# Will this change to a Trainium2 kernel pass its check?

The kernel runs 3 model parts in a row (sana, mpt1b, qwenmoe) on the 8 cores of one Trainium2 chip. It is written with Tile and Bass and kept as a source tree under src/, which a build step joins into one file. The check builds it, runs it in the instruction-level simulator with the race detector on, and compares the outputs with a reference. The source before the change passes.

## The change

~~~diff
--- /dev/null
+++ b/src/common/late_mean.py
@@ -0,0 +1,21 @@
+from src.common import norm
+from src.common.base import ALU, BF16, F32, P
+def column_loads(kn, name, parts):
+    kts = max(first + src.shape[1] for _, first, src in parts)
+    t = kn.keep(name, [P, kts], BF16)
+    return t, [(t[0:rows, first : first + src.shape[1]], src) for rows, first, src in parts]
+def times(kn, out, vec, rows, weights, engine):
+    ps = kn.psum("aux", list(out.shape), F32)
+    last = len(rows) - 1
+    for k, n in enumerate(rows):
+        v = vec[0:n, k : k + 1].to_broadcast([n, P])
+        kn.nc.tensor.matmul(ps[:], lhsT=v, rhs=weights[k][0:n], start=k == 0, stop=k == last)
+    kn.evac.copy(out, ps[:], engine)
+def moments(kn, key, s, eps):
+    mv, r = kn.keep("late_mv", [P, 2], F32, slot=(key, s)), kn.keep("m_rstd", [P, 1], F32, slot=(key, s))
+    norm.gathered_into(kn, mv[:], (key, s))
+    norm.rstd(kn, r[:], mv[:, 1:2], eps)
+    return mv[:, 0:1], r[:]
+def without_mean(kn, out, acc, mean, sums):
+    kn.nc.vector.scalar_tensor_tensor(out=out, in0=sums, scalar=mean, in1=acc, op0=ALU.mult, op1=ALU.subtract, reverse1=True)
+
--- a/src/common/norm.py
+++ b/src/common/norm.py
@@ -15,4 +15,6 @@
     kn.nc.gpsimd.tensor_tensor(out=out, in0=out, in1=kn.const.half[0 : out.shape[0], :], op=ALU.pow)
 def gathered(kn, key, n=P):
     return moments(kn, kn["stats"][0:n, kn.stat_slot(key)].rearrange("p r c -> p (r c)"), n)
+def gathered_into(kn, out, key):
+    kn.nc.vector.bn_aggr(out=out, in_=kn["stats"][:, kn.stat_slot(key)].rearrange("p r c -> p (r c)"))
 
--- a/src/main.py
+++ b/src/main.py
@@ -13,7 +13,7 @@
     cols, rows = (None, AXES), (AXES, None)
     spec = {f"{layer}_w_{w}": cols for layer in ("mpt1b", "qwenmoe") for w in "qkv"}
     spec |= {"sana_w_mup": cols, "sana_b_mup": (AXES,), "mpt1b_w_o": cols, "mpt1b_w_up": cols, "mpt1b_w_down": rows, "qwenmoe_w_o": rows}
-    spec |= {v: (AXES,) for v in ("mpt1b_g_a", "mpt1b_g_m", "mpt1b_slope", "qwenmoe_g_a", "qwenmoe_b_q", "qwenmoe_b_k", "qwenmoe_b_v")}
+    spec |= {v: (AXES,) for v in ("mpt1b_g_m", "mpt1b_slope", "qwenmoe_g_a", "qwenmoe_b_q", "qwenmoe_b_k", "qwenmoe_b_v")}
     return spec | {f"qwenmoe_{c}_past": (None, AXES, None, None) for c in "kv"}
 def tile_stack_sana_mpt1b_qwenmoe_kernel(tc, ins, outs):
     with ExitStack() as stack:
--- a/src/memory.py
+++ b/src/memory.py
@@ -11,7 +11,7 @@
     "r2": 32768,
     "r3": 24576,
     "r4": 8192,
-    "con": 3712,
+    "con": 3872,
     "a": 8192,
     "b": 11264,
     "c": 10560,
--- a/src/mpt1b/norms.py
+++ b/src/mpt1b/norms.py
@@ -1,11 +1,14 @@
-from src.common import norm
+import concourse.bass as bass
+from src.common import late_mean, norm
 from src.common.base import ALU, BF16, F32, P
 from src.common.columns import send, turn
 from src.common.rows import spread
-from src.mpt1b.config import COLS, EPS
+from src.mpt1b.config import COLS, EPS, KT
 def gain_loads(kn):
     g = kn.keep("gains", [P, 3, COLS], BF16)
-    return [(g, [spread(g[:, i, :], kn.ins[v][:]) for i, v in enumerate(("mpt1b_g_a", "mpt1b_g_m", "qwenmoe_g_a"))])]
+    own = kn.ins["mpt1b_g_a"][bass.ds(kn.pid * COLS, COLS)], kn.ins["mpt1b_g_m"][:], kn.ins["qwenmoe_g_a"][:]
+    column = kn.ins["mpt1b_g_a"][:].rearrange("(p k) -> p k", k=KT)
+    return [(g, [spread(g[:, i, :], v) for i, v in enumerate(own)]), late_mean.column_loads(kn, "g_a_col", [(P, 0, column)])]
 def center(kn, key, s, x, gain):
     mv, h = norm.gathered(kn, (key, s)), kn.tile("m_rows", [P, COLS], BF16)
     kn.nc.vector.scalar_tensor_tensor(out=h[:], in0=x, scalar=mv[:, 0:1], in1=kn["gains"][:, gain, :], op0=ALU.subtract, op1=ALU.mult)
@@ -15,7 +18,9 @@
 def send_normal(kn, key, s, h):
     send(kn, (key, s), kn["g1"][:, s], turn(kn, h, "m_cols", 2, "act", ways=2), spread=16)
 def first(kn, s):
-    return center(kn, "x3", s, kn["x3"][:, s, 0:COLS], 0)
+    h = kn.tile("m_rows", [P, COLS], BF16)
+    kn.nc.vector.tensor_tensor(out=h[:], in0=kn["x3"][:, s, 0:COLS], in1=kn["gains"][:, 0, :], op=ALU.mult)
+    return h
 def second(kn, s):
     return center(kn, "m_x2", s, kn["m_x2", s][:], 1)
 
--- a/src/mpt1b/plan.py
+++ b/src/mpt1b/plan.py
@@ -6,6 +6,7 @@
     "m_hid": ("b", 0, 2), "m_hid_t": ("b", 4096, 2), "m_part": ("r4", 0, 2),
     "m_x2": ("c", 0, 1), "y1": ("b", 9728, 3), "m_rows": ("kt", 4096, 2), "m_cols": ("kt", 5120, 5),
     "slope": ("con", 1952, 1), "slope_row": ("con", 1984, 1), "place": ("con", 2496, 1),
-    "m_max": ("con", 3264, 4), "m_sum": ("con", 3392, 4), "m_rstd": ("con", 3520, 6), "gains": ("d", 1152, 1),
+    "m_max": ("con", 3264, 4), "m_sum": ("con", 3392, 4), "m_rstd": ("d", 576, 10), "late_mv": ("con", 3520, 6), "g_a_col": ("con", 3840, 1),
+    "qkv_g": ("a", 1024, 1), "m_free": ("a", 4096, 2), "gains": ("d", 1152, 1),
 }
 
--- a/src/mpt1b/qkv.py
+++ b/src/mpt1b/qkv.py
@@ -1,7 +1,7 @@
-from src.common import transpose
+from src.common import late_mean, transpose
 from src.common.base import ALU, BF16, F32, P
 from src.common.matmul import accumulate
-from src.mpt1b.config import COLS, HEADS, KT, SCALE, SLOTS
+from src.mpt1b.config import COLS, EPS, HEADS, KT, SCALE, SLOTS
 def prepare(kn):
     kn.keep("m_v", [P, SLOTS, COLS], BF16)
     kn.keep("m_kt", [P, HEADS, SLOTS * P], BF16)
@@ -15,11 +15,19 @@
     return accumulate(kn, [kn["g1"][:, s, k, :] for k in ks], outs, first=ks[0] == 0, last=ks[-1] == KT - 1)
 def finish(kn, s, accs):
     kn.kept["event", "m_qkv", s] = multiply(kn, s, accs, range(KT // 2, KT))
-    r, qk = kn["m_rstd", ("x3", s)][:], kn.tile("m_qk", [P, 2 * COLS], BF16)
-    kn.nc.vector.tensor_scalar(out=qk[:, 0:COLS], in0=accs[0][:], scalar1=r, scalar2=SCALE, op0=ALU.mult, op1=ALU.mult)
-    kn.evac.scale(qk[:, COLS:], accs[1][:], r, "act")
-    kn.evac.scale(kn["m_v"][:, s, :], accs[2][:], r, "act")
+    mean, r = late_mean.moments(kn, "x3", s, EPS)
+    qk, rq = kn.tile("m_qk", [P, 2 * COLS], BF16), kn.tile("rstd", [P, 1], F32)
+    kn.nc.vector.tensor_scalar(out=rq[:], in0=r, scalar1=SCALE, scalar2=None, op0=ALU.mult)
+    outs = (qk[:, 0:COLS], rq[:]), (qk[:, COLS:], r), (kn["m_v"][:, s, :], r)
+    for i, (out, by) in enumerate(outs):
+        t = kn.tile("m_free", [P, COLS], F32)
+        late_mean.without_mean(kn, t[:], accs[i][:], mean, kn["qkv_g"][:, i, :])
+        kn.evac.scale(out, t[:], by, "act")
     return qk
+def sums(kn):
+    out = kn.keep("qkv_g", [P, 3, COLS], F32)
+    for i, n in enumerate("qkv"):
+        late_mean.times(kn, out[:, i, :], kn["g_a_col"], [P] * KT, kn[f"mpt1b_{n}"], "act")
 def turn_qk(kn, s, qk):
     ps = transpose.blocks(kn, qk, 4)
     qt = kn.keep("m_qt", [P, HEADS, P], BF16, slot=s)
--- a/src/sana/plan.py
+++ b/src/sana/plan.py
@@ -7,6 +7,7 @@
     "sana_qt": ("b", 5120, 2), "state": ("b", 6656, 1), "key_sum": ("b", 7424, 1), "den": ("b", 7456, 2), "scaled": ("kt", 7680, 1),
     "xn": ("c", 0, 2), "res": ("c", 0, 1), "x3": ("c", 4480, 1),
     "rows0": ("c", 6720, 1), "rows1": ("c", 7488, 1), "rows2": ("c", 8256, 1), "rows3": ("c", 9024, 1), "rows4": ("c", 9792, 1),
-    "mix3": ("a", 0, 1), "by_core": ("b", 8640, 1), "keep_last": ("b", 8672, 1), "sana_g_m": ("d", 0, 1), "sana_b_m": ("d", 576, 1), "x_own": ("kt", 0, 1), "b_o": ("kt", 2240, 1),
+    "mix3": ("a", 0, 1), "by_core": ("b", 8640, 1), "keep_last": ("b", 8672, 1), "sana_g_m": ("d", 0, 1), "g_m_col": ("con", 3712, 1), "b_m_col": ("con", 3776, 1),
+    "up_g": ("kt", 13952, 1), "up_b": ("kt", 15072, 1), "x_own": ("kt", 0, 1), "b_o": ("kt", 2240, 1),
 }
 
--- a/src/sana/up.py
+++ b/src/sana/up.py
@@ -1,4 +1,4 @@
-from src.common import norm
+from src.common import late_mean
 from src.common.base import ACTF, ALU, BF16, F32, P
 from src.common.columns import send, turn
 from src.common.rows import spread_own
@@ -6,25 +6,31 @@
 from src.sana.config import COLS, EPS, HID_P
 from src.sana.project import project
 def vector_loads(kn):
-    out = []
+    g = kn.keep("sana_g_m", [P, COLS], BF16)
+    out = [(g, spread_own(kn, g, kn.ins["sana_g_m"]))]
     for key in ("g_m", "b_m"):
-        t = kn.keep(f"sana_{key}", [P, COLS], BF16)
-        out.append((t, spread_own(kn, t, kn.ins[f"sana_{key}"])))
+        v = kn.ins[f"sana_{key}"]
+        main, tail = v[0:2048].rearrange("(p k) -> p k", k=16), v[2048:].rearrange("(q a) -> q a", a=2)
+        out.append(late_mean.column_loads(kn, f"{key}_col", [(P, 0, main), (96, 16, tail)]))
     return out
-def second_norm(kn, s):
-    dve, x2 = kn.nc.vector, kn["res", s][:]
-    mv, r = norm.gathered(kn, ("x2", s)), kn.tile("rstd", [P, 1], F32)
-    norm.rstd(kn, r[:], mv[:, 1:2], EPS)
-    part, h = kn.tile("scaled", [P, COLS], F32), kn["rows"].next()
-    dve.scalar_tensor_tensor(out=part[:], in0=x2, scalar=mv[:, 0:1], in1=kn["sana_g_m"][:], op0=ALU.subtract, op1=ALU.mult)
-    dve.scalar_tensor_tensor(out=h[:, 0:COLS], in0=part[:], scalar=r[:], in1=kn["sana_b_m"][:], op0=ALU.mult, op1=ALU.add)
+def sums(kn):
+    w, b = kn["sana_wup"], kn["b_m_col"]
+    kn.nc.vector.memset(b[96:97, 17:18], 1.0)
+    for name, vec, last in (("up_g", kn["g_m_col"], 96), ("up_b", b, 97)):
+        out = kn.keep(name, [P, COLS], F32)
+        late_mean.times(kn, out[:], vec, [P] * 16 + [96, last], w, "act")
+def scaled(kn, s):
+    h = kn["rows"].next()
+    kn.nc.vector.tensor_tensor(out=h[:, 0:COLS], in0=kn["res", s][:], in1=kn["sana_g_m"][:], op=ALU.mult)
     return h
 def send_normal(kn, s, h):
     send(kn, ("h2", s), kn["g1"][:, s], turn(kn, h, "cols", 3, "act", ways=2), tail=TAIL, spread=16)
 def up(kn, s):
-    acc = project(kn, "up", kn["g1"], kn["sana_wup"], s, [P] * 16 + [96, 97])
-    h = kn["rows"].next()
-    kn.nc.scalar.activation(out=h[:, 0:COLS], in_=acc[:], func=ACTF.Gelu_apprx_tanh)
+    acc = project(kn, "up", kn["g1"], kn["sana_wup"], s, [P] * 16 + [96, 96])
+    (mean, r), t, h = late_mean.moments(kn, "x2", s, EPS), kn.tile("scaled", [P, COLS], F32), kn["rows"].next()
+    late_mean.without_mean(kn, t[:], acc[:], mean, kn["up_g"][:])
+    kn.nc.vector.scalar_tensor_tensor(out=t[:], in0=t[:], scalar=r, in1=kn["up_b"][:], op0=ALU.mult, op1=ALU.add)
+    kn.nc.scalar.activation(out=h[:, 0:COLS], in_=t[:], func=ACTF.Gelu_apprx_tanh)
     return h
 def send_hidden(kn, s, h):
     send(kn, ("hid", s), kn["g0"][:, s], turn(kn, h[:, 0:COLS], "cols", 4, "dve", ways=4), spread=HID_P // 8)
--- a/src/schedule.py
+++ b/src/schedule.py
@@ -55,7 +55,8 @@
         oproj.project_out(kn, s)
     drip("o", 2)
     for s in range(3):
-        up.send_normal(kn, s, up.second_norm(kn, s))
+        up.send_normal(kn, s, up.scaled(kn, s))
+    up.sums(kn)
     hs = {0: up.up(kn, 0)}
     drip("up", 0)
     hs[1] = up.up(kn, 1)
@@ -72,6 +73,7 @@
         norms.send_normal(kn, "h1", s, norms.first(kn, s))
     drip("down", 2)
     mix.send_mix(kn, 3, last)
+    mpt_qkv.sums(kn)
 def mpt1b(kn):
     turn_keys = iter(zip(range(keys.CHUNKS), ("act", "dve") * 4))
     mpt_qkv.prepare(kn)
@@ -91,7 +93,7 @@
         if s == 0:
             oproj.project_out(kn, 3)
         if s == 1:
-            up.send_normal(kn, 3, up.second_norm(kn, 3))
+            up.send_normal(kn, 3, up.scaled(kn, 3))
         if s < 2:
             qk[s + 1] = mpt_qkv.finish(kn, s + 1, accs[s + 1])
             attend.send_mix(kn, s, ps[s])
~~~

## Review

Nothing has been printed yet beyond the change itself. The change moves both mean subtractions behind the matmuls, adds tiles at new offsets and grows region con to 3872. In what order does src/schedule.py run the sana and mpt1b steps, and which tiles are opened or read on both sides of the changes at old lines 58, 74 and 94?

~~~text
$ cat -n src/schedule.py | sed -n '1,80p'
1	from src.common import vectors
2	from src.mpt1b import attend, norms, out
3	from src.mpt1b import loads as mpt_loads
4	from src.mpt1b import mlp as mpt_mlp
5	from src.mpt1b import oproj as mpt_oproj
6	from src.mpt1b import qkv as mpt_qkv
7	from src.qwenmoe import attend as q_attend
8	from src.qwenmoe import keys
9	from src.qwenmoe import loads as q_loads
10	from src.qwenmoe import norm as q_norm
11	from src.qwenmoe import oproj as q_oproj
12	from src.qwenmoe import qkv as q_qkv
13	from src.sana import down, ln1, loads, mix, oproj, qkv, state, up
14	def head(kn):
15	    load = kn.stream.load
16	    load([ln1.load(kn, 0), ln1.vector_loads(kn), ln1.load(kn, 1)], kn.nc.scalar)
17	    load(loads.heads(kn, "kv", (0, 4, 8, 12, 17)))
18	    load([ln1.load(kn, 2), ln1.load(kn, 3)])
19	    load(loads.heads(kn, "q", (0, 8, 17)))
20	    xs = [ln1.normal(kn, s) for s in range(2)]
21	    vectors.turn(kn, "ln1_vec", kn["vec_rows"])
22	    for prepare in (ln1.bias_rows, qkv.prepare):
23	        prepare(kn)
24	    later = []
25	    between = [lambda: later.append(ln1.normal(kn, 2)), lambda: later.append(ln1.normal(kn, 3))]
26	    qkv.keys_values(kn, (0, 1), [((0, 1), xs, (("act", "dve"), ("act",)))], between)
27	    load(oproj.residual_loads(kn))
28	    load(loads.output(kn))
29	    load(up.vector_loads(kn))
30	    load(loads.up(kn))
31	    load(loads.down(kn))
32	    for prepare in (state.prepare, mix.prepare, down.prepare, keys.prepare, attend.prepare, kn.const.attention):
33	        prepare(kn)
34	    load(norms.gain_loads(kn) + attend.slope_loads(kn))
35	    qkv.keys_values(kn, (2, 3), [((2, 3), later, (("act", "dve"),))])
36	def sana(kn):
37	    drip = kn.stream.drip
38	    kn.stream.later(mpt_loads.qkv(kn))
39	    mixes = {}
40	    qkv.prepare_rows(kn)
41	    oproj.residual(kn)
42	    qs = {0: qkv.queries(kn, 0)}
43	    state.collect(kn)
44	    kn.const.sequences(kn)
45	    for s in range(1, 4):
46	        qs[s] = qkv.queries(kn, s)
47	        if s > 1:
48	            mix.send_mix(kn, s - 2, mix.turn_mix(kn, mixes[s - 2]))
49	        mixes[s - 1] = mix.mix(kn, s - 1, qkv.turn_queries(kn, qs[s - 1]))
50	    mix.send_mix(kn, 2, mix.turn_mix(kn, mixes[2]))
51	    mixes[3] = mix.mix(kn, 3, qkv.turn_queries(kn, qs[3]))
52	    oproj.project_out(kn, 0)
53	    last = mix.turn_mix(kn, mixes[3], "mix3")
54	    for s in range(1, 3):
55	        oproj.project_out(kn, s)
56	    drip("o", 2)
57	    for s in range(3):
58	        up.send_normal(kn, s, up.second_norm(kn, s))
59	    hs = {0: up.up(kn, 0)}
60	    drip("up", 0)
61	    hs[1] = up.up(kn, 1)
62	    up.send_hidden(kn, 0, hs[0])
63	    drip("up", 1)
64	    hs[2] = up.up(kn, 2)
65	    up.send_hidden(kn, 1, hs[1])
66	    up.send_hidden(kn, 2, hs[2])
67	    drip("up", 2)
68	    for s in range(3):
69	        down.down(kn, s)
70	    drip("down", 0)
71	    for s in range(3):
72	        norms.send_normal(kn, "h1", s, norms.first(kn, s))
73	    drip("down", 2)
74	    mix.send_mix(kn, 3, last)
75	def mpt1b(kn):
76	    turn_keys = iter(zip(range(keys.CHUNKS), ("act", "dve") * 4))
77	    mpt_qkv.prepare(kn)
78	    mpt_oproj.prepare(kn)
79	    accs, ps = {0: mpt_qkv.begin(kn, 0)}, {}
80	    kn.stream.hold("m_begin", 0)
~~~

The first question on the schedule is being answered by its lines 1 to 80. In the remaining lines, what runs after the mpt1b layer starts, and what does each step wait for?

~~~text
$ cat -n src/schedule.py | sed -n '80,156p'
80	    kn.stream.hold("m_begin", 0)
81	    early, late = mpt_loads.down(kn)
82	    kn.stream.load(mpt_loads.output(kn) + mpt_loads.up(kn) + early)
83	    kn.stream.later(late + q_loads.qkv(kn))
84	    qk = {0: mpt_qkv.finish(kn, 0, accs[0])}
85	    attend.slope_rows(kn)
86	    for s in range(3):
87	        if s < 2:
88	            accs[s + 1] = mpt_qkv.begin(kn, s + 1)
89	        mpt_qkv.turn_qk(kn, s, qk[s])
90	        ps[s] = [attend.scores(kn, s, h) for h in range(2)]
91	        if s == 0:
92	            oproj.project_out(kn, 3)
93	        if s == 1:
94	            up.send_normal(kn, 3, up.second_norm(kn, 3))
95	        if s < 2:
96	            qk[s + 1] = mpt_qkv.finish(kn, s + 1, accs[s + 1])
97	            attend.send_mix(kn, s, ps[s])
98	    mpt_oproj.project(kn, 0)
99	    attend.send_mix(kn, 2, ps[2])
100	    for s in range(1, 3):
101	        mpt_oproj.project(kn, s)
102	    hidden = up.up(kn, 3)
103	    for s in range(3):
104	        norms.send_normal(kn, "m_h2", s, norms.second(kn, s))
105	    hs = {0: mpt_mlp.up(kn, 0)}
106	    kn.stream.drip("m_up", 0, count=4)
107	    up.send_hidden(kn, 3, hidden)
108	    hs[1] = mpt_mlp.up(kn, 1)
109	    kn.stream.load(keys.load(kn, i) for i in range(4))
110	    kn.stream.load(q_loads.small(kn))
111	    kn.stream.drip("m_up", 1, count=6)
112	    mpt_mlp.turn_hidden(kn, 0, hs[0])
113	    mpt_mlp.down(kn, 0)
114	    mpt_mlp.turn_hidden(kn, 1, hs[1])
115	    down.down(kn, 3)
116	    kn.ex.settle(1)
117	    for _ in range(4):
118	        keys.turn(kn, *next(turn_keys))
119	    kn.stream.load(keys.load(kn, i) for i in range(4, 8))
120	    kn.stream.load(q_loads.values(kn))
121	    out.reduce(kn, 0)
122	    q_norm.send_normal(kn)
123	    mpt_mlp.down(kn, 1)
124	    for _ in range(4):
125	        keys.turn(kn, *next(turn_keys))
126	def last(kn):
127	    q_qkv.project(kn)
128	    hidden = mpt_mlp.up(kn, 2)
129	    kn.stream.load(q_loads.output(kn))
130	    q_qkv.rotate(kn)
131	    q_attend.new_score(kn)
132	    q_qkv.masked(kn)
133	    down.send_rows(kn, range(4))
134	    scores = q_attend.scores(kn)
135	    mpt_mlp.turn_hidden(kn, 2, hidden)
136	    q_attend.softmax(kn, scores)
137	    mpt_mlp.down(kn, 2)
138	    out.reduce(kn, 1)
139	    q_attend.values(kn)
140	    q_oproj.project(kn)
141	    out.send_rows(kn, (0, 1))
142	    for s in range(4):
143	        down.store(kn, s)
144	    for s in range(2):
145	        out.store(kn, s)
146	    out.reduce(kn, 2)
147	    out.send_rows(kn, (2,))
148	    out.store(kn, 2)
149	    q_oproj.finish(kn)
150	def run(kn):
151	    with kn.tc.manual_schedule():
152	        head(kn)
153	        sana(kn)
154	        mpt1b(kn)
155	        last(kn)
156	        kn.ex.settle()
~~~

The schedule shows up(kn, 3) at line 102 running late, after the mpt1b attention, while the change reads up_g and up_b there. How large is each region in src/memory.py, and what limits the sum of the regions?

~~~text
$ cat -n src/memory.py | sed -n '1,28p'
1	from src.mpt1b.plan import PLACES as MPT1B
2	from src.qwenmoe.plan import PLACES as QWENMOE
3	from src.sana.plan import PLACES as SANA
4	REGIONS = {
5	    "g0": 20480,
6	    "g1": 20480,
7	    "x": 17920,
8	    "kt": 16384,
9	    "st": 2624,
10	    "r1": 32768,
11	    "r2": 32768,
12	    "r3": 24576,
13	    "r4": 8192,
14	    "con": 3712,
15	    "a": 8192,
16	    "b": 11264,
17	    "c": 10560,
18	    "d": 2688,
19	}
20	COMMON = {
21	    "g0": ("g0", 0, 1), "g1": ("g1", 0, 1), "x": ("x", 0, 1), "stats": ("st", 0, 1),
22	    "ident": ("con", 0, 1), "block": ("con", 256, 1), "causal": ("con", 512, 1),
23	    "vec_rows": ("con", 768, 1), "ln1_vec": ("con", 1024, 1), "ln_stats": ("con", 1184, 2),
24	    "sum16": ("con", 1440, 1), "odd16": ("con", 1472, 1), "ones": ("con", 1504, 1), "half": ("con", 1536, 1),
25	    "stat_out": ("con", 1568, 6), "mean_var": ("con", 1760, 4), "rstd": ("con", 1888, 2),
26	}
27	PLACES = COMMON | SANA | MPT1B | QWENMOE
28	BANKS = {"acc": (0, 4), "tp": (4, 2), "aux": (6, 2)}
~~~

Which tiles do the plans place in the regions, with which offsets and slot counts, so that the new entries can be checked against neighbours?

~~~text
$ grep -rnE '\("[a-z0-9]+", [0-9]+, [0-9]+\)' src
src/mpt1b/plan.py:3:    "mpt1b_q": ("r3", 0, 1), "mpt1b_k": ("r3", ROWS, 1), "mpt1b_v": ("r3", 2 * ROWS, 1), "mpt1b_o": ("r4", 0, 1),
src/mpt1b/plan.py:4:    "mpt_up": ("r1", 0, 1), "mpt_down0": ("x", 0, 1), "mpt_down1": ("r2", 0, 1),
src/mpt1b/plan.py:5:    "m_qk": ("b", 0, 2), "m_v": ("b", 2048, 1), "m_kt": ("b", 3584, 1), "m_qt": ("b", 5120, 3), "m_p": ("b", 6656, 4), "m_pt": ("b", 9728, 2),
src/mpt1b/plan.py:6:    "m_hid": ("b", 0, 2), "m_hid_t": ("b", 4096, 2), "m_part": ("r4", 0, 2),
src/mpt1b/plan.py:7:    "m_x2": ("c", 0, 1), "y1": ("b", 9728, 3), "m_rows": ("kt", 4096, 2), "m_cols": ("kt", 5120, 5),
src/mpt1b/plan.py:8:    "slope": ("con", 1952, 1), "slope_row": ("con", 1984, 1), "place": ("con", 2496, 1),
src/mpt1b/plan.py:9:    "m_max": ("con", 3264, 4), "m_sum": ("con", 3392, 4), "m_rstd": ("con", 3520, 6), "gains": ("d", 1152, 1),
src/qwenmoe/plan.py:3:    "qwenmoe_q": ("r3", 0, 1), "qwenmoe_k": ("r3", ROWS, 1), "qwenmoe_v": ("r3", 2 * ROWS, 1), "q_wo": ("r1", 0, 1),
src/qwenmoe/plan.py:4:    "key_t": ("kt", 0, 1), "k_raw": ("a", 0, 4), "values": ("r2", 16384, 1), "q_ht": ("st", 2112, 1),
src/qwenmoe/plan.py:5:    "q_rows": ("c", 6720, 1), "q_cols": ("c", 7744, 1), "q_bias": ("b", 8192, 1), "q_cos": ("d", 0, 1), "q_sin": ("d", 256, 1), "q_p": ("con", 1984, 1), "sum_tmp": ("con", 768, 1), "eye16": ("con", 768, 1),
src/sana/plan.py:4:    "sana_wk": ("r1", 0, 1), "sana_wv": ("r1", QKV, 1), "sana_wq": ("r1", 2 * QKV, 1),
src/sana/plan.py:5:    "sana_wo": ("r2", 0, 1), "sana_wup": ("r2", W, 1), "sana_wdown": ("r2", 2 * W, 1),
src/sana/plan.py:6:    "sana_k": ("b", 0, 1), "sana_v": ("b", 2304, 1), "cols": ("kt", 8832, 5),
src/sana/plan.py:7:    "sana_qt": ("b", 5120, 2), "state": ("b", 6656, 1), "key_sum": ("b", 7424, 1), "den": ("b", 7456, 2), "scaled": ("kt", 7680, 1),
src/sana/plan.py:8:    "xn": ("c", 0, 2), "res": ("c", 0, 1), "x3": ("c", 4480, 1),
src/sana/plan.py:9:    "rows0": ("c", 6720, 1), "rows1": ("c", 7488, 1), "rows2": ("c", 8256, 1), "rows3": ("c", 9024, 1), "rows4": ("c", 9792, 1),
src/sana/plan.py:10:    "mix3": ("a", 0, 1), "by_core": ("b", 8640, 1), "keep_last": ("b", 8672, 1), "sana_g_m": ("d", 0, 1), "sana_b_m": ("d", 576, 1), "x_own": ("kt", 0, 1), "b_o": ("kt", 2240, 1),
src/memory.py:21:    "g0": ("g0", 0, 1), "g1": ("g1", 0, 1), "x": ("x", 0, 1), "stats": ("st", 0, 1),
src/memory.py:22:    "ident": ("con", 0, 1), "block": ("con", 256, 1), "causal": ("con", 512, 1),
src/memory.py:23:    "vec_rows": ("con", 768, 1), "ln1_vec": ("con", 1024, 1), "ln_stats": ("con", 1184, 2),
src/memory.py:24:    "sum16": ("con", 1440, 1), "odd16": ("con", 1472, 1), "ones": ("con", 1504, 1), "half": ("con", 1536, 1),
src/memory.py:25:    "stat_out": ("con", 1568, 6), "mean_var": ("con", 1760, 4), "rstd": ("con", 1888, 2),
~~~

The change places late_mv at con 3520 with 6 slots against ten slots of m_rstd, and src/schedule.py reaches late_mean.moments for x2 at four values of s and x3 at three. A slot shortage is a first hazard; neighbours of up_g at kt 13952 a second. What do the pages in docs/ say on releases, slots and overlapping offsets under a manual schedule?

~~~text
$ grep -rnE 'release|offset=|overlapp|manual_schedule' docs
(library or docs, not printed)
~~~

The docs grep showed docs/trainium-docs/programming-models/02-tile.md as the page on tiles by hand (lines 48 to 65) and on the manual schedule (184 onward). There an SBUF or PSUM tile placed with offset= holds back its first write until every earlier-written tile that it overlaps has been used for the last time. What exactly happens to an old tile that is read after a newer tile took its bytes?

~~~text
$ cat -n docs/trainium-docs/programming-models/02-tile.md | sed -n '44,68p'
(library or docs, not printed)
~~~

By the page, a new SBUF or PSUM tile placed with offset= is not written until each older written tile that it overlaps has had its final use. Hazards: kt, a, d, con bytes; aux banks; exchange waits lost by first and scaled; weight loads behind sums. The next hazard is the weights that sums reads early: how do load, later, drip and hold in src/common/stream.py order the weight transfers against the matmuls of begin and finish?

~~~text
$ cat -n src/common/stream.py | sed -n '1,45p'
1	from src.common.base import BF16, P
2	from src.common.order import hold
3	RING = 12
4	DESCRIPTOR = 1024
5	def cut(src):
6	    run = 2 * src.shape[-1]
7	    return {"max_dma_last_dim": DESCRIPTOR} if run > DESCRIPTOR and run % DESCRIPTOR == 0 else {}
8	class Stream:
9	    def __init__(self, kn):
10	        self.kn, self.tc, self.nc, self.turn = kn, kn.tc, kn.nc, 0
11	        self.waiting = []
12	        self.ring = [kn.tc.alloc_semaphore(f"stream{i}") for i in range(RING)]
13	    def load(self, pieces, queue=None):
14	        queue = queue or self.nc.sync
15	        pieces = list(pieces)
16	        for at in range(0, len(pieces), RING):
17	            group = pieces[at : at + RING]
18	            sems = [self.ring[(self.turn + i) % RING] for i in range(len(group))]
19	            self.turn += len(group)
20	            done = {(sem, 16 * len(loads)): [tile] for sem, (tile, loads) in zip(sems, group)}
21	            with self.tc.tile_critical(done=done):
22	                for sem, (_, loads) in zip(sems, group):
23	                    for dst, src in loads:
24	                        queue.dma_start(out=dst, in_=src, **cut(src)).then_inc(sem, 16)
25	    def hold(self, *event):
26	        hold(self.kn, self.nc.sync, self.kn[("event", *event)], "loads keep clear of the exchange")
27	    def later(self, pieces):
28	        self.waiting += pieces
29	    def drip(self, *event, count=1):
30	        now, self.waiting = self.waiting[:count], self.waiting[count:]
31	        if now:
32	            self.hold(*event)
33	            self.load(now)
34	class Weights:
35	    def __init__(self, kn, name, cuts, columns):
36	        self.cuts, self.tiles = list(zip(cuts, cuts[1:])), []
37	        for i, (a, b) in enumerate(self.cuts):
38	            self.tiles.append(kn.arena.tile(name, [P, b - a, columns], BF16, part=i, at=a * columns * 2))
39	        kn.kept[name] = self
40	    def __getitem__(self, k):
41	        return next(t[:, k - a, :] for (a, b), t in zip(self.cuts, self.tiles) if a <= k < b)
42	    def pieces(self, loads):
43	        return [(t, list(loads(a, b, t))) for (a, b), t in zip(self.cuts, self.tiles)]
44	def piece(tile, *loads):
45	    return tile, list(loads)
~~~

A drip without count= issues one waiting piece from the sync queue after its event (stream.py lines 29 to 33), and src/schedule.py holds six such drips before line 75. How many pieces does qkv in src/mpt1b/loads.py hold, and in which row order does it place the weights that g_a_col must match?

~~~text
$ cat -n src/mpt1b/loads.py | sed -n '1,23p'
1	from src.common.base import P
2	from src.common.split import k_major
3	from src.common.stream import Weights
4	from src.mpt1b.config import COLS, D, KT, UP
5	def spread(kn, layer, name, cuts=(0, 8, KT)):
6	    w = kn.ins[f"{layer}_w_{name}"][:, :].rearrange("(p k) n -> p k n", k=KT)
7	    return Weights(kn, f"{layer}_{name}", cuts, COLS).pieces(lambda a, b, t: [(t[:], w[:, a:b, :])])
8	def qkv(kn, layer="mpt1b"):
9	    return [piece for pieces in zip(*(spread(kn, layer, n) for n in "qkv")) for piece in pieces]
10	def output(kn):
11	    src = k_major(kn.ins["mpt1b_w_o"][:, :])
12	    return Weights(kn, "mpt1b_o", (0, 8, KT), COLS).pieces(lambda a, b, t: [(t[:], src[:, a:b, :])])
13	def up(kn, step=2):
14	    w = kn.ins["mpt1b_w_up"][:, :].rearrange("(p k) n -> p k n", k=KT)
15	    return Weights(kn, "mpt_up", range(0, KT + 1, step), UP).pieces(lambda a, b, t: [(t[:], w[:, a:b, :])])
16	def down(kn):
17	    src = k_major(kn.ins["mpt1b_w_down"][:, :])
18	    half = UP // P // 2
19	    parts = [Weights(kn, f"mpt_down{i}", range(half + 1), D) for i in range(2)]
20	    return [w.pieces(lambda a, b, t, i=i: [(t[:], src[:, half * i + a : half * i + b, :])]) for i, w in enumerate(parts)]
21	def down_tile(kn, k):
22	    half = UP // P // 2
23	    return kn[f"mpt_down{k // half}"][k % half]
~~~

The mpt1b loader is being read for its pieces and row order. In which row order does src/sana/loads.py place sana_wup, including the 192 tail rows and the bias row 96, against which g_m_col and b_m_col are laid out?

~~~text
$ cat -n src/sana/loads.py | sed -n '1,41p'
1	from src.common import split
2	from src.common.base import P
3	from src.common.stream import Weights
4	from src.sana.config import COLS, D, FIRST, HID_KT, HID_P, HW, KT, RUNS, head_cols
5	PARTS = ((slice(0, split.MAIN), split.main_cols), (slice(split.MAIN, COLS), split.tail_cols))
6	def heads(kn, names, cuts):
7	    cols, out = head_cols(kn.pid), []
8	    for n in names:
9	        w, b = kn.ins[f"sana_w_{n}"], kn.ins[f"sana_b_{n}"]
10	        body = split.k_major(w[0 : 17 * P, cols])
11	        def loads(i, j, t, w=w, b=b, body=body):
12	            if j < KT:
13	                return [(t[:], body[:, i:j, :])]
14	            return [(t[0:64, 0, :], w[17 * P : D, cols]), (t[64:65, 0, :], b[cols].unsqueeze(0))]
15	        out.append(Weights(kn, f"sana_w{n}", (*cuts, KT), HW).pieces(loads))
16	    return [p for group in zip(*out) for p in group]
17	def up(kn, cuts=(0, 8, 16, KT)):
18	    w, b = kn.ins["sana_w_mup"], kn.ins["sana_b_mup"]
19	    body = w[0:2048, :].rearrange("(p k) n -> p k n", k=16)
20	    def loads(i, j, t):
21	        if j < KT:
22	            return [(t[:], body[:, i:j, :])]
23	        return [(t[0:96], w[2048:D, :].rearrange("(q a) n -> q a n", a=2)), (t[96:97, 1, :], b[:].unsqueeze(0))]
24	    return Weights(kn, "sana_wup", cuts, COLS).pieces(loads)
25	def down(kn, cuts=(0, 10, HID_KT)):
26	    w, b = kn.ins["sana_w_mdown"], kn.ins["sana_b_mdown"]
27	    def loads(i, j, t):
28	        for at, of in PARTS:
29	            cols = of(kn.pid)
30	            yield t[0:HID_P, :, at], w[:, cols].rearrange("(p k) n -> p k n", k=HID_KT)[:, i:j, :]
31	            if j == HID_KT:
32	                yield t[HID_P : HID_P + 1, j - i - 1, at], b[cols].unsqueeze(0)
33	    return Weights(kn, "sana_wdown", cuts, COLS).pieces(loads)
34	def output(kn, cuts=(0, 8, KT)):
35	    w = kn.ins["sana_w_o"]
36	    def loads(i, j, t):
37	        for at, of in PARTS:
38	            for a, b in RUNS:
39	                src = w[FIRST[a] : FIRST[a] + HW * (b - a), of(kn.pid)].rearrange("(p k) n -> p k n", k=KT)
40	                yield t[16 * a : 16 * b, :, at], src[:, i:j, :]
41	    return Weights(kn, "sana_wo", cuts, COLS).pieces(loads)
~~~

Six pieces of mpt1b q, k, v match the six drips, and both loaders use the (p k) order of the new columns, with bias in row 96 of k 17. These lines close the layout and load hazards. Whether up_g at kt 13952 stands clear of the five cols slots from kt 8832 depends on the largest cols tile. Which calls of src/ pass cols or m_cols to turn, with how many blocks, and which lines name the tiles on region kt, a and aux in src/sana?

~~~text
$ grep -rnE 'turn\(kn, .*"|"cols"|"mix3"|"scaled"|"aux"|psum\("tp"|key_t"|memset' src
src/mpt1b/attend.py:8:    kn.nc.gpsimd.memset(slope[:], 0.0)
src/mpt1b/attend.py:12:    kn.nc.gpsimd.memset(place[:], 0.0)
src/mpt1b/attend.py:20:    sc = kn.psum("aux", [P, n], F32)
src/mpt1b/out.py:7:    acc, got = kn.psum("aux", [P, COLS], F32), received(kn, s)
src/mpt1b/norms.py:16:    send(kn, (key, s), kn["g1"][:, s], turn(kn, h, "m_cols", 2, "act", ways=2), spread=16)
src/qwenmoe/plan.py:4:    "key_t": ("kt", 0, 1), "k_raw": ("a", 0, 4), "values": ("r2", 16384, 1), "q_ht": ("st", 2112, 1),
src/qwenmoe/attend.py:10:    sc, qm = kn.psum("aux", [SEQS, HEADS, PAST], F32), scratch.view(kn, "masked")
src/qwenmoe/attend.py:34:    pe, ps = kn.nc.tensor, kn.psum("tp", [P, 2 * HEADS, SEQS], BF16)
src/qwenmoe/attend.py:40:    acc, cache = kn.psum("aux", [P, HEADS, SEQS], F32), kn["values"]
src/qwenmoe/qkv.py:24:    ps = kn.psum("tp", [P, HEADS, SEQS], BF16)
src/qwenmoe/keys.py:7:    kn.keep("key_t", [P, P, QUARTER], BF16)
src/qwenmoe/keys.py:13:    raw, ps = kn["k_raw", i], kn.psum("tp", [P, STEP, P], BF16)
src/qwenmoe/keys.py:16:    kn.evac.copy(kn["key_t"][:, :, i * STEP : (i + 1) * STEP], ps[:].rearrange("e j p -> e p j"), engine)
src/qwenmoe/keys.py:18:    return kn["key_t"][:, 4 * pair : 4 * pair + 4, :].rearrange("e q j -> e (q j)")
src/sana/down.py:7:    kn.nc.gpsimd.memset(kn["g0"][96:P, :, HID_KT - 1, :], 1.0)
src/sana/mix.py:8:    ps = kn.psum("aux", [P, HW + 16], F32)
src/sana/mix.py:23:def turn_mix(kn, rows, name="cols"):
src/sana/mix.py:24:    return turn(kn, rows[:, 0:HW], name, 3, "act", ways=3)
src/sana/mix.py:29:    nc.gpsimd.memset(by_core[:], 1.0)
src/sana/mix.py:31:        nc.gpsimd.memset(by_core[:, r : r + 1], 0.0)
src/sana/state.py:8:    ps = kn.psum("aux", [P, 3, 132], F32)
src/sana/plan.py:6:    "sana_k": ("b", 0, 1), "sana_v": ("b", 2304, 1), "cols": ("kt", 8832, 5),
src/sana/plan.py:7:    "sana_qt": ("b", 5120, 2), "state": ("b", 6656, 1), "key_sum": ("b", 7424, 1), "den": ("b", 7456, 2), "scaled": ("kt", 7680, 1),
src/sana/plan.py:10:    "mix3": ("a", 0, 1), "by_core": ("b", 8640, 1), "keep_last": ("b", 8672, 1), "sana_g_m": ("d", 0, 1), "sana_b_m": ("d", 576, 1), "x_own": ("kt", 0, 1), "b_o": ("kt", 2240, 1),
src/sana/up.py:18:    part, h = kn.tile("scaled", [P, COLS], F32), kn["rows"].next()
src/sana/up.py:23:    send(kn, ("h2", s), kn["g1"][:, s], turn(kn, h, "cols", 3, "act", ways=2), tail=TAIL, spread=16)
src/sana/up.py:30:    send(kn, ("hid", s), kn["g0"][:, s], turn(kn, h[:, 0:COLS], "cols", 4, "dve", ways=4), spread=HID_P // 8)
src/sana/qkv.py:39:    return turn(kn, q, "sana_qt", 3, "dve")
src/sana/ln1.py:16:        kn.nc.gpsimd.memset(kn["g1"][p : p + 1, :, KT - 1, :], 1.0)
src/sana/ln1.py:29:    ps = kn.psum("tp", [P, len(chunk), len(slots), P], BF16)
src/schedule.py:21:    vectors.turn(kn, "ln1_vec", kn["vec_rows"])
src/schedule.py:53:    last = mix.turn_mix(kn, mixes[3], "mix3")
src/common/transpose.py:4:    ps = kn.psum("tp", [width, n, rows], BF16)
src/common/rows.py:13:            kn.nc.gpsimd.memset(t[:, columns:], 0.0)
src/common/consts.py:9:            pool.memset(t[:], 1.0)
src/common/consts.py:16:        pool.memset(self.half[:], -0.5)
src/common/consts.py:25:        pool.memset(self.causal[:], 0.0)
src/common/consts.py:31:            pool.memset(t[:], 1.0)
src/common/vectors.py:5:    kn.nc.gpsimd.memset(raw[:], 0.0)
src/common/vectors.py:14:    ps, out = kn.psum("tp", [P, n], BF16), kn.keep(name, [P, n], F32)
(41 lines in all)
~~~

cols is at most four blocks (1024 bytes), so five slots from 8832 end at 13952, where up_g starts: no overlap. key_t is first written in keys.py line 16, after up 3. The regions sum to 212608 bytes before the change and 212768 after. How much SBUF per partition do the docs allow on trn2?

~~~text
$ grep -rnE '(SBUF|sbuf).*(208|207|212|usable|per partition)|(208|207) ?Ki?B|21[0-9],?[0-9]{3} (B|byte)' docs
(library or docs, not printed)
~~~

The docs grep pointed to docs/trainium-docs/memories/01-sbuf.md line 22, which gives about 208 KiB usable after a reserve; 208 KiB would be 212992 bytes, 224 more than 212768. What is the exact reserve in that page, so that those 224 bytes are known to exist?

~~~text
$ grep -rnE 'reserve|usable|16 KiB|16384|SBUF size' docs/trainium-docs/memories/01-sbuf.md
(library or docs, not printed)
~~~

Lines 286 to 288 of 01-sbuf.md take 16 KiB, 97 and 32 bytes off 224 KiB, which leaves 212863 bytes, 95 above 212768; this closes the arena size unless another pool exists. The broadcast lhsT of times, reverse1 and the tolerance stay open but likely harmless. The memory, slot, count and load hazards close on read lines.

## Verdict

1. The change sends x*g without the mean and subtracts mean*sums after the matmul, so h2 and h1 no longer wait for statistics.
2. Remote writes: h2 follows project_out, which needs each core's mix, likely sent after its queries read g1; h1 follows down, which needs each core's hid, sent after its up.
3. kt: cols ends at 8832+5*1024=13952, where up_g starts; up_b ends at 16192 of 16384. key_t is first written by keys.turn (schedule.py 118), after up 3 (102).
4. a: mix3 takes 768 bytes, qkv_g ends at 4096, m_free at 6144; k_raw loads at 109, after the last finish (96).
5. d: m_rstd takes 576 to 896, under gains at 1152. late_mv has six slots for seven tiles; the seventh waits for x2 0, last used in up 0: no cycle.
6. The arena grows to 212768 of 212863 bytes.
7. Six drips load all six qkv pieces before sums.
8. aux: state.py, mix.py use it before sums, attend.py and out.py after.
9. Row orders match in both loaders; bias row 96 is multiplied by 1.0.
10. Open: broadcast lhsT, reverse1 and rounding when the mean is large; this weighs most, yet likely passes.

Forecast: passes.

## The check

~~~text
tile_stack_sana_mpt1b_qwenmoe.py: 51 modules, 1344 lines
Relative error of output 0 in the simulator: 2.703e-03
Relative error of output 1 in the simulator: 4.012e-03
Relative error of output 2 in the simulator: 4.909e-03
1 passed
~~~

## What the pass rests on

The changed kernel passed, with relative errors of 2.7e-03, 4.0e-03 and 4.9e-03, so lhsT, reverse1 and rounding hold in this run. The choice to test is where up_g and up_b lie: written before line 59 of the old schedule, read by up 3 after m_rows and m_cols of norms.first. How do the lines of src/sana/plan.py read now?

~~~text
$ cat -n src/sana/plan.py | sed -n '1,12p'
1	W = 280 * 18 * 2
2	QKV = 288 * 18 * 2
3	PLACES = {
4	    "sana_wk": ("r1", 0, 1), "sana_wv": ("r1", QKV, 1), "sana_wq": ("r1", 2 * QKV, 1),
5	    "sana_wo": ("r2", 0, 1), "sana_wup": ("r2", W, 1), "sana_wdown": ("r2", 2 * W, 1),
6	    "sana_k": ("b", 0, 1), "sana_v": ("b", 2304, 1), "cols": ("kt", 8832, 5),
7	    "sana_qt": ("b", 5120, 2), "state": ("b", 6656, 1), "key_sum": ("b", 7424, 1), "den": ("b", 7456, 2), "scaled": ("kt", 7680, 1),
8	    "xn": ("c", 0, 2), "res": ("c", 0, 1), "x3": ("c", 4480, 1),
9	    "rows0": ("c", 6720, 1), "rows1": ("c", 7488, 1), "rows2": ("c", 8256, 1), "rows3": ("c", 9024, 1), "rows4": ("c", 9792, 1),
10	    "mix3": ("a", 0, 1), "by_core": ("b", 8640, 1), "keep_last": ("b", 8672, 1), "sana_g_m": ("d", 0, 1), "g_m_col": ("con", 3712, 1), "b_m_col": ("con", 3776, 1),
11	    "up_g": ("kt", 13952, 1), "up_b": ("kt", 15072, 1), "x_own": ("kt", 0, 1), "b_o": ("kt", 2240, 1),
12	}
~~~

Line 11 of src/sana/plan.py holds the offset of up_g, and line 7 of the printed mpt1b plan holds m_rows at kt 4096 with two slots of 512 bytes. What does the build do when up_g, 1120 bytes long, is placed at kt 4096, on both of those slots?

The offset 13952 keeps up_g on bytes of kt that no tile writes between up.sums and the last up, for slot 3. At 4096 up_g would cover both slots of m_rows. norms.first writes m_rows on the vector engine in sana(), and its first write must wait for the last use of up_g. That use is without_mean of up 3, issued later in mpt1b() on the same engine in fixed order. The two should wait on each other, so Tile's scheduler should refuse the kernel as a deadlock at the build.

~~~diff
--- a/src/sana/plan.py
+++ b/src/sana/plan.py
@@ -8,6 +8,6 @@
     "xn": ("c", 0, 2), "res": ("c", 0, 1), "x3": ("c", 4480, 1),
     "rows0": ("c", 6720, 1), "rows1": ("c", 7488, 1), "rows2": ("c", 8256, 1), "rows3": ("c", 9024, 1), "rows4": ("c", 9792, 1),
     "mix3": ("a", 0, 1), "by_core": ("b", 8640, 1), "keep_last": ("b", 8672, 1), "sana_g_m": ("d", 0, 1), "g_m_col": ("con", 3712, 1), "b_m_col": ("con", 3776, 1),
-    "up_g": ("kt", 13952, 1), "up_b": ("kt", 15072, 1), "x_own": ("kt", 0, 1), "b_o": ("kt", 2240, 1),
+    "up_g": ("kt", 4096, 1), "up_b": ("kt", 15072, 1), "x_own": ("kt", 0, 1), "b_o": ("kt", 2240, 1),
 }
 
~~~

Deadlock at the build: Tile's scheduler stops because m_rows in norms.first waits for the release of up_g, whose last read by up 3 comes later on the vector engine. The simulator does not start.

~~~text
tile_stack_sana_mpt1b_qwenmoe.py: 51 modules, 1344 lines
E   concourse.bass_interp.DeadlockException: Deadlock detected!
E   Tile m_rows_1252 (needed by I-1253, InstTensorTensor from src/mpt1b/norms.py:22) is waiting for a slot of tag 'm_rows' (without tag= or offset=, a tile's tag is its name) of pool 'arena' (bufs=2); live tiles on the bytes of that tag's free slots: up_g_995.
E   If tiles on the same bytes must be live at the same time, give one of them other bytes, for example with offset= or a larger ring window.
Core 0 deadlocked waiting for tile slot m_rows_1252 (space=SB, bytes=65536, tag=Some("m_rows_arena_95")) in I-1253
(cores stuck: [0]; every core's waits and its program are in check.log)
1 failed
~~~

## Why

up_g is written by up.sums in sana() and last read by without_mean of up 3 in mpt1b(). At kt 13952 in src/sana/plan.py it starts where the five slots of cols end, clear of m_rows at 4096, and the changed kernel passed. With only up_g moved to kt 4096, Tile's scheduler stopped at the build: m_rows, needed at src/mpt1b/norms.py line 22 (norms.first), waited for a slot on whose bytes up_g was live. In src/schedule.py up 3 comes after norms.first, and both use the vector engine under manual_schedule. The message names up_g, not its reader; the runs do not isolate the exchange order or the weight loads. To carry away: in these runs a tile still to be read after another tile's first write held on separate bytes and failed on shared ones.

Read before the verdict: src/schedule.py:1-80, src/schedule.py:80-156, src/memory.py:1-28, docs/trainium-docs/programming-models/02-tile.md:44-68, src/common/stream.py:1-45, src/mpt1b/loads.py:1-23, src/sana/loads.py:1-41.
